# Will this change to a Trainium2 kernel pass its check?

The kernel runs 3 model parts in a row (dino, conformer, roberta) on the 8 cores of one Trainium2 chip. It is written with Tile and Bass and kept as a source tree under src/, which a build step joins into one file. The check builds it, runs it in the instruction-level simulator with the race detector on, and compares the outputs with a reference. The source before the change passes.

## The change

~~~diff
--- a/src/common/home.py
+++ b/src/common/home.py
@@ -18,19 +18,21 @@
                 if rank == 0:
                     for view, queue in zip(pair, (self.nc.sync, self.nc.scalar)):
                         self.apart.add(self.copy_out(view, queue))
-    def copy_out(self, view, queue=None):
-        return (queue or self.nc.sync).dma_start(out=view(self.out), in_=view(self.landed))
+    def copy_out(self, view, queue=None, src=None):
+        return (queue or self.nc.sync).dma_start(out=view(self.out), in_=view(self.landed) if src is None else src)
 class Backlog:
     def __init__(self, exchange):
         self.exchange, self.todo = exchange, []
-    def add(self, home, rows=128):
-        for lo in range(0, home.out.shape[0], rows):
-            self.todo.append((home, lambda t, lo=lo: t[lo : lo + rows, :]))
+    def add(self, home, rows=128, first=0):
+        for lo in range(first, home.out.shape[0], rows):
+            self.add_part(home, lambda t, lo=lo: t[lo : lo + rows, :])
+    def add_part(self, home, view, src=None):
+        self.todo.append(lambda: home.copy_out(view, src=src))
     def run(self, n=1, behind=None):
         now, self.todo = self.todo[:n], self.todo[n:]
         for _, rank in self.exchange.arms(ENG.SP):
             if rank == 0:
-                copies = [home.copy_out(view) for home, view in now]
+                copies = [copy() for copy in now]
                 if behind is not None:
                     follow(self.exchange.tc, copies[0], behind, "a quiet time of the queues begins here")
 
--- a/src/common/stream.py
+++ b/src/common/stream.py
@@ -1,7 +1,7 @@
 from src.common.names import BF16, P, bytes_of
 from src.common.order import follow
 RING = 8
-EASY, STEADY, BRISK = 2, 3, 5
+EASY, STEADY, BRISK = 2, 3, 7
 class Load:
     def __init__(self, name, shape, copies, tile=None):
         self.name, self.shape, self.copies, self.tile = name, list(shape), copies, tile
--- a/src/conformer/mlp_1.py
+++ b/src/conformer/mlp_1.py
@@ -94,5 +94,4 @@
         c.stream.upto(c.wp1.loads[3], depth=BRISK)
         beside()
         c.exchange.sent("p_sent", mlp.parts, block=True)
-    c.areas["x_in"].end()
 
--- a/src/dino/traffic.py
+++ b/src/dino/traffic.py
@@ -1,7 +1,7 @@
 from src.common.exchange import HALF, Transfer, crosses
 from src.common.home import HOME_SENT
 from src.common.names import CORES, DIE, P
-from src.dino.config import G, KH, KN, NC, NEXT_T, TG, output_tile
+from src.dino.config import G, KH, KN, NC, NEXT_D, NEXT_T, TG, output_tile
 from src.dino.plan import FPC, NFC, OUT_CHUNKS
 ATTENTION = (*(f"h{c}" for c in range(NC)), "gotA", "gotB")
 MLP = (
@@ -32,6 +32,12 @@
     to_pair(k, "x2", run(0), run(1))
 def first_run(rank, part):
     return 8 * (rank % 2 ^ part) + G * (rank // 2)
+def late_stores(k, next_x, backlog):
+    rows = DIE * P
+    for j, x in enumerate(next_x):
+        backlog.add_part(k.home, lambda t, j=j: t[j * P : (j + 1) * P, 0:NEXT_D], x[:])
+    backlog.add_part(k.home, lambda t: t[0:rows, NEXT_D:])
+    backlog.add(k.home, first=rows)
 def place(c, landed, rank):
     m0, n, part = OUT_CHUNKS[c]
     first, col = first_run(rank, part), output_tile(m0, rank % 2)
@@ -62,8 +68,16 @@
     acquire = [x[:, cols(side)] for x in next_x for side in range(2)]
     k.exchange.go_in_parts(Transfer(f"next{m0}", sends, acquire, engines=HALF, sent=HOME_SENT), part == 1)
 def send_home(k, behind):
-    chunks = range(len(OUT_CHUNKS))
-    copies = lambda landed, rank: [(0, place(c, landed, rank), k.rows[c][:]) for c in chunks]
-    k.exchange.go(k.home.transfer("rows", copies), behind=behind)
+    def copies(landed, rank):
+        for c, (m0, _, part) in enumerate(OUT_CHUNKS):
+            to, src = place(c, landed, rank), k.rows[c][:]
+            skip = DIE * P - TG * first_run(rank, part) if m0 < KN else 0
+            if skip <= 0:
+                yield 0, to, src
+            elif skip < G * TG:
+                g, skip = divmod(skip, TG)
+                assert g == G - 1
+                yield 0, to[skip:, g, :], src[skip:, g, :]
+    k.exchange.go(k.home.transfer("rows", lambda landed, rank: list(copies(landed, rank))), behind=behind)
     k.exchange.sent(HOME_SENT, [t[:] for t in k.rows], block=True)
 
--- a/src/schedule.py
+++ b/src/schedule.py
@@ -14,7 +14,7 @@
 from src.dino.ln2 import oproj_ln2_gate_up
 from src.dino.plan import Dino
 from src.dino.start import ln1_and_qk
-from src.dino.traffic import open_attention, open_mlp
+from src.dino.traffic import late_stores, open_attention, open_mlp
 from src.roberta.plan import Roberta
 from src.roberta.stages import layers
 from src.roberta.start import prepare
@@ -56,10 +56,11 @@
             self.stream.upto(self.conformer.f1down, behind=self.start.counted, depth=BRISK)
     def run_conformer(self):
         c = self.conformer
-        self.backlog.add(self.dino.home)
+        late_stores(self.dino, c.xs, self.backlog)
         open_early(c)
-        mlp_1(c, self.start, lambda: self.backlog.run(3))
+        mlp_1(c, self.start, lambda: self.backlog.run(4))
         attention(c, lambda: self.backlog.run(2))
+        c.areas["x_in"].end()
         self.roberta = Roberta(self.prog, self.ins[2], self.outs[2])
         open_late(c, self.roberta.x_in)
         convolution(c)
@@ -73,4 +74,5 @@
             self.stream.upto(self.roberta.w[0, "w_up"], depth=STEADY)
     def run_roberta(self):
         layers(self.roberta, self.backlog.run)
+        assert not self.backlog.todo
 
~~~

## Review

The diff moves the end of area x_in from mlp_1 to src/schedule.py after attention, stretches the backlog with partial stores, and adds an assert that backlog.todo is empty. From the schedule.py hunks: in which order do the stages run, and how many backlog copies does each take?

~~~text
$ cat -n src/schedule.py | sed -n '22,80p'
22	    with contextlib.ExitStack() as stack:
23	        schedule = Schedule(Program(tc, stack), ins, outs)
24	        with tc.manual_schedule():
25	            schedule.run_dino()
26	            schedule.run_conformer()
27	            schedule.run_roberta()
28	class Schedule:
29	    def __init__(self, prog, ins, outs):
30	        self.prog, self.ins, self.outs = prog, ins, outs
31	        self.stream, self.backlog = prog.stream, prog.backlog
32	    def run_dino(self):
33	        k = self.dino = Dino(self.prog, self.ins[0], self.outs[0])
34	        k.place_attention()
35	        open_attention(k)
36	        ln1_and_qk(k)
37	        attend(k)
38	        k.place_mlp()
39	        self.conformer = Conformer(self.prog, self.ins[1], self.outs[1])
40	        open_mlp(k, self.conformer.xs)
41	        oproj_ln2_gate_up(k)
42	        rest_of_hidden(k)
43	        self.conformer.plan_loads()
44	        self.conformer.place()
45	        self.conformer.make_constants()
46	        self.stream.upto(self.conformer.f1up, depth=EASY)
47	        self.start = Start(self.conformer)
48	        mlp_down(k, self.conformer.xs, self.beside_down, self.start.turn)
49	    def beside_down(self, i):
50	        if i == 9:
51	            self.start.count_early(0, 1)
52	        if i == 10:
53	            self.start.count_early(2, 3)
54	            bank = self.dino.areas["down_ps"].tile([P, 1024], BF16, "vectors", tag="down")
55	            self.start.normalize(bank)
56	            self.stream.upto(self.conformer.f1down, behind=self.start.counted, depth=BRISK)
57	    def run_conformer(self):
58	        c = self.conformer
59	        self.backlog.add(self.dino.home)
60	        open_early(c)
61	        mlp_1(c, self.start, lambda: self.backlog.run(3))
62	        attention(c, lambda: self.backlog.run(2))
63	        self.roberta = Roberta(self.prog, self.ins[2], self.outs[2])
64	        open_late(c, self.roberta.x_in)
65	        convolution(c)
66	        mlp_2(c, self.roberta.x_in, self.beside_mlp_2)
67	        self.backlog.add(c.home)
68	    def beside_mlp_2(self, what):
69	        if what == "up":
70	            self.stream.upto(self.roberta.w[0, "w_v"], depth=BRISK)
71	            prepare(self.roberta)
72	        elif what == "rows":
73	            self.stream.upto(self.roberta.w[0, "w_up"], depth=STEADY)
74	    def run_roberta(self):
75	        layers(self.roberta, self.backlog.run)
~~~

The lines gave the order: mlp_1, attention, then open_late, convolution and mlp_2, with backlog runs of 3 and 2 before roberta; they did not show what opens or ends the areas near x_in. Where in src are x_in, xs, areas, end() and the backlog runs named?

~~~text
$ grep -rnE 'x_in|\bxs\b|\.end\(\)|backlog|between\(|HOME_SENT|next_x' src
src/dino/down.py:19:def mlp_down(k, next_x, beside, ahead):
src/dino/down.py:37:                hand_over(k, c, next_x)
src/dino/down.py:52:        ps.end()
src/dino/down.py:56:    k.w_down.end()
src/dino/down.py:57:    k.areas["mlp"].end()
src/dino/down.py:58:    k.areas["keep"].end()
src/dino/traffic.py:2:from src.common.home import HOME_SENT
src/dino/traffic.py:8:    "ln2_0", "ln2_1", *(f"hid{c}" for c in range(NFC)), "x2", "rows", HOME_SENT,
src/dino/traffic.py:13:def open_mlp(k, next_x):
src/dino/traffic.py:14:    k.exchange.open([k.h2all[:], k.hid_got[:], k.x2h[:], k.home.landed, *(x[:] for x in next_x)], MLP)
src/dino/traffic.py:49:def hand_over(k, c, next_x):
src/dino/traffic.py:59:                to, src = next_x[core ^ tile], k.rows[c][at : at + size, g, :]
src/dino/traffic.py:62:    acquire = [x[:, cols(side)] for x in next_x for side in range(2)]
src/dino/traffic.py:63:    k.exchange.go_in_parts(Transfer(f"next{m0}", sends, acquire, engines=HALF, sent=HOME_SENT), part == 1)
src/dino/traffic.py:68:    k.exchange.sent(HOME_SENT, [t[:] for t in k.rows], block=True)
src/dino/start.py:22:    k.areas["x_in"].end()
src/dino/start.py:127:        k.areas["x_in"].end(*(f"xt0_{i}" for i in range(3)), *(f"xt{c}" for c in range(1, NC)), "ln1_row")
src/dino/start.py:128:        k.raw_q.end()
src/dino/start.py:129:        k.raw_k.end()
src/dino/start.py:171:        k.raw_v.end()
src/dino/ln2.py:97:        w.end()
src/dino/ln2.py:117:    lease.end()
src/dino/plan.py:10:    Area("x_in", 23),
src/dino/plan.py:38:        x_in, ins, keep = self.areas["x_in"], self.ins, self.areas["keep"]
src/dino/plan.py:41:        self.xt0 = [x_in.tile([P, D // 3], BF16, f"xt0_{i}") for i in range(3)]
src/dino/plan.py:42:        self.xt = [x_in.tile([P, D], BF16, f"xt{c}") for c in range(1, NC)]
src/dino/plan.py:48:        self.ln1_row = x_in.tile([2, D], BF16, "ln1_row")
src/dino/plan.py:51:        self.bias_row, bias_row = lone_row("bias_row", x_in, [row("b_q"), row("b_k"), row("b_v")], HD)
src/dino/attention.py:150:    k.areas["attention"].end()
src/dino/gate_up.py:48:    k.gate[c].end()
src/dino/gate_up.py:49:    k.up[c].end()
src/dino/gate_up.py:63:        k.areas[name].end()
src/schedule.py:31:        self.stream, self.backlog = prog.stream, prog.backlog
src/schedule.py:40:        open_mlp(k, self.conformer.xs)
src/schedule.py:48:        mlp_down(k, self.conformer.xs, self.beside_down, self.start.turn)
src/schedule.py:59:        self.backlog.add(self.dino.home)
src/schedule.py:61:        mlp_1(c, self.start, lambda: self.backlog.run(3))
src/schedule.py:62:        attention(c, lambda: self.backlog.run(2))
src/schedule.py:64:        open_late(c, self.roberta.x_in)
src/schedule.py:66:        mlp_2(c, self.roberta.x_in, self.beside_mlp_2)
(95 lines in all)
~~~

The listing stopped at 40 of 95 lines; it showed hand_over at src/dino/traffic.py:49-63 as sender into next_x, and did not show the conformer's users of x_in. What parts of rows does send_home place, to which ranks and columns does hand_over send, and does the new skip of KN-bounded chunks match it?

~~~text
$ cat -n src/dino/traffic.py | sed -n '1,70p'
1	from src.common.exchange import HALF, Transfer, crosses
2	from src.common.home import HOME_SENT
3	from src.common.names import CORES, DIE, P
4	from src.dino.config import G, KH, KN, NC, NEXT_T, TG, output_tile
5	from src.dino.plan import FPC, NFC, OUT_CHUNKS
6	ATTENTION = (*(f"h{c}" for c in range(NC)), "gotA", "gotB")
7	MLP = (
8	    "ln2_0", "ln2_1", *(f"hid{c}" for c in range(NFC)), "x2", "rows", HOME_SENT,
9	    *sorted({f"next{m0}" for m0, _, _ in OUT_CHUNKS if m0 < KN}),
10	)
11	def open_attention(k):
12	    k.exchange.open([k.h[:], k.gotA[:], k.gotB[:]], ATTENTION)
13	def open_mlp(k, next_x):
14	    k.exchange.open([k.h2all[:], k.hid_got[:], k.x2h[:], k.home.landed, *(x[:] for x in next_x)], MLP)
15	def to_pair(k, sem, *copies):
16	    k.exchange.go(Transfer.across(sem, 1, *copies))
17	def exchange_heads(k):
18	    pattern = "R p (S t) -> S p R t"
19	    k.exchange.all_to_all("gotA", k.gotA[:], k.mixA[:], pattern)
20	    k.exchange.all_to_all("gotB", k.gotB[0 : P // 2], k.mixB[:], pattern)
21	    return k.nc.vector.tensor_copy(k.gotB[P // 2 : P, 0::2, :], k.gotB[0 : P // 2, 1::2, :])
22	def send_hidden(k, c):
23	    f = slice(c * FPC, (c + 1) * FPC)
24	    to_pair(k, f"hid{c}", *((k.hid_got[:, 1 - side, f, :], k.hid[:, side, f, :]) for side in range(2)))
25	def output_runs(side):
26	    return (0, KN, KN * side), (KN, KH - KN, 2 * KN + (KH - KN) * side)
27	def send_residual(k):
28	    def run(i):
29	        m, n, _ = output_runs(0)[i]
30	        first = lambda rank: output_runs(1 - rank % 2)[i][2]
31	        return k.x2h[:, 1, m : m + n], lambda rank: k.x2[:, first(rank) : first(rank) + n, :]
32	    to_pair(k, "x2", run(0), run(1))
33	def first_run(rank, part):
34	    return 8 * (rank % 2 ^ part) + G * (rank // 2)
35	def place(c, landed, rank):
36	    m0, n, part = OUT_CHUNKS[c]
37	    first, col = first_run(rank, part), output_tile(m0, rank % 2)
38	    runs = landed.rearrange("(s p) n -> p s n", p=TG)
39	    return runs[:, first : first + G, col * P : (col + n) * P]
40	def pieces(rank, part):
41	    found = []
42	    for g in range(G):
43	        first = TG * (first_run(rank, part) + g)
44	        for tile in range(NEXT_T // P):
45	            lo, hi = max(first, P * tile), min(first + TG, P * (tile + 1))
46	            if lo < hi:
47	                found.append((tile, lo - P * tile, g, lo - first, hi - lo))
48	    return found
49	def hand_over(k, c, next_x):
50	    m0, n, part = OUT_CHUNKS[c]
51	    if m0 >= KN:
52	        return
53	    cols = lambda side: slice(output_tile(m0, side) * P, (output_tile(m0, side) + n) * P)
54	    def sends(rank):
55	        copies = []
56	        for tile, row, g, at, size in sorted(pieces(rank, part), key=lambda piece: -piece[-1]):
57	            first = tile // DIE * DIE
58	            for core in range(first, first + DIE):
59	                to, src = next_x[core ^ tile], k.rows[c][at : at + size, g, :]
60	                copies.append((core, to[row : row + size, cols(rank % 2)], src))
61	        return sorted(copies, key=lambda copy: not crosses(rank, copy[0]))
62	    acquire = [x[:, cols(side)] for x in next_x for side in range(2)]
63	    k.exchange.go_in_parts(Transfer(f"next{m0}", sends, acquire, engines=HALF, sent=HOME_SENT), part == 1)
64	def send_home(k, behind):
65	    chunks = range(len(OUT_CHUNKS))
66	    copies = lambda landed, rank: [(0, place(c, landed, rank), k.rows[c][:]) for c in chunks]
67	    k.exchange.go(k.home.transfer("rows", copies), behind=behind)
68	    k.exchange.sent(HOME_SENT, [t[:] for t in k.rows], block=True)
~~~

The diff's late_stores and skip use G, KN, NEXT_D, TG, DIE and OUT_CHUNKS. What are the values of these names, and where are they defined in src?

~~~text
$ grep -rnE '\b(G|KH|KN|NC|NEXT_D|NEXT_T|TG|NFC|FPC|OUT_CHUNKS|DIE|CORES|P|HALF|T|D)\b.* = |def output_tile|def crosses|return .*(core|m0|rank)|OUT_CHUNKS =|BRISK|HOME_SENT' src
src/dino/traffic.py:2:from src.common.home import HOME_SENT
src/dino/traffic.py:8:    "ln2_0", "ln2_1", *(f"hid{c}" for c in range(NFC)), "x2", "rows", HOME_SENT,
src/dino/traffic.py:31:        return k.x2h[:, 1, m : m + n], lambda rank: k.x2[:, first(rank) : first(rank) + n, :]
src/dino/traffic.py:34:    return 8 * (rank % 2 ^ part) + G * (rank // 2)
src/dino/traffic.py:61:        return sorted(copies, key=lambda copy: not crosses(rank, copy[0]))
src/dino/traffic.py:63:    k.exchange.go_in_parts(Transfer(f"next{m0}", sends, acquire, engines=HALF, sent=HOME_SENT), part == 1)
src/dino/traffic.py:68:    k.exchange.sent(HOME_SENT, [t[:] for t in k.rows], block=True)
src/dino/config.py:2:T = 1152
src/dino/config.py:4:D = 1536
src/dino/config.py:12:G = 2
src/dino/config.py:13:TG = TL // G
src/dino/config.py:16:KH = KT // 2
src/dino/config.py:19:NC = len(CHUNKS)
src/dino/config.py:22:NEXT_T, NEXT_D = 1024, 1024
src/dino/config.py:23:KN = NEXT_D // P // 2
src/dino/config.py:29:def output_tile(m, side):
src/dino/start.py:2:from src.common.stream import BRISK, EASY, STEADY
src/dino/start.py:133:        k.stream.upto(k.gate[1], depth=BRISK)
src/dino/ln2.py:3:from src.common.stream import BRISK, EASY, STEADY
src/dino/ln2.py:18:        return bank[:, (m - m0) * TG : (m - m0 + 1) * TG]
src/dino/ln2.py:94:    k.stream.upto(k.up[3], depth=BRISK)
src/dino/ln2.py:98:    k.stream.upto(k.w_down.loads[5], depth=BRISK)
src/dino/plan.py:27:NFC = FH // FC
src/dino/plan.py:28:FPC = FC // P
src/dino/plan.py:31:OUT_CHUNKS = ((0, 2, 0), (0, 2, 1), (2, 2, 0), (2, 2, 1), (4, 2, 0), (4, 2, 1))
src/dino/ln1.py:6:HALF = KT // 2
src/schedule.py:4:from src.common.stream import BRISK, EASY, STEADY
src/schedule.py:56:            self.stream.upto(self.conformer.f1down, behind=self.start.counted, depth=BRISK)
src/schedule.py:70:            self.stream.upto(self.roberta.w[0, "w_v"], depth=BRISK)
src/common/home.py:4:HOME_SENT = "home_sent"
src/common/home.py:13:        return Transfer(sem, sends, acquire=[part(self.landed)], sent=HOME_SENT)
src/common/stream.py:4:EASY, STEADY, BRISK = 2, 3, 5
src/common/names.py:7:P = 128
src/common/names.py:8:CORES = 8
src/common/names.py:9:DIE = 4
src/common/exchange.py:7:HALF = 8
src/common/exchange.py:11:    return PhysicalAddress.from_phys(logical_to_physical_core_id(logical), node_id=arm.pa.node_id)
src/common/exchange.py:12:def crosses(a, b):
src/common/exchange.py:46:        return cls(sem, lambda rank: [(rank ^ distance, of(dst, rank), of(src, rank)) for dst, src in copies], **how)
src/common/exchange.py:48:        return sum(self.count(a, to) for a in range(CORES) for to, _, _ in self.table[a] if to == rank)
(65 lines in all)
~~~

The greps gave T 1152, G 2, NEXT_D 1024, DIE 4 and P 128; KH and TL stayed unresolved to numbers, and src/dino/traffic.py:59 showed that core c holds tile c^i in next_x[i]. For the moved end of x_in, which conformer lines place areas, name x_in or xs, and end areas?

~~~text
$ grep -rnE 'Area\(|x_in|\bxs\b|\.end\(|Areas|above|areas\[|open_early|open_late|exchange\.open|beside\(' src/conformer
src/conformer/norm.py:6:    return Moments(c.prog, c.areas["work"], chunks, EPS, at_once=at_once)
src/conformer/norm.py:8:    rows = c.areas["rows"].tile([P, D], BF16, f"rows_{name}", tag="rows")
src/conformer/traffic.py:17:def open_early(c):
src/conformer/traffic.py:19:    c.exchange.open(recv, EARLY)
src/conformer/traffic.py:20:def open_late(c, next_x):
src/conformer/traffic.py:22:    c.exchange.open([*recv, next_x[:, 1, :], c.home.landed], LATE)
src/conformer/mlp_1.py:14:        shares = self.c.xs[j][:].rearrange("p (side share n) -> p share side n", side=2, share=2)
src/conformer/mlp_1.py:27:        c.vec.make(0, bank, c.consts.ident, c.areas["parameters"])
src/conformer/mlp_1.py:31:        self.own.normalize(run_of(0, FIRST_TURN[0][0]), c.xs[0][:, run_of(0, FIRST_TURN[0][0])])
src/conformer/mlp_1.py:41:    with c.areas["mlp"] as c.ph:
src/conformer/mlp_1.py:47:            return turns[j].normalize(slice(0, D), c.xs[j][:])
src/conformer/mlp_1.py:54:        c.diag = c.areas["taps"].tile([P, TAPS * NT, P], BF16, "diag")
src/conformer/mlp_1.py:63:        start.own.in_step(of_tile(c.xs[0]), FIRST_TURN, first, begun=True)
src/conformer/mlp_1.py:82:        c.along.make_half_selectors(c.areas["parameters"])
src/conformer/mlp_1.py:85:        c.f1up.end()
src/conformer/mlp_1.py:89:        save_rest = mlp.down_own_whole("b_f1down", c.xs[0])
src/conformer/mlp_1.py:90:        c.f1down.end()
src/conformer/mlp_1.py:95:        beside()
src/conformer/mlp_1.py:97:    c.areas["x_in"].end()
src/conformer/mlp.py:54:                        beside()
src/conformer/mlp.py:60:            done.end(*runners)
src/conformer/project.py:45:    c.wk.end()
src/conformer/project.py:46:    c.wq.end()
src/conformer/project.py:58:    c.wv.end()
src/conformer/guard.py:54:            soft = RowSoftmax(nc, c.areas["work"], *(t[:] for t in s), scale=Q_SCALE)
src/conformer/mlp_2.py:10:    with c.areas["mlp"] as c.ph:
src/conformer/mlp_2.py:18:        beside("up")
src/conformer/mlp_2.py:20:        c.f2up.end()
src/conformer/mlp_2.py:27:        c.f2down.end()
src/conformer/mlp_2.py:30:        beside("rows")
src/conformer/mlp_2.py:34:        c.areas[name].end()
src/conformer/mlp_2.py:50:        load.end()
src/conformer/plan.py:11:    Area("parameters", 9, whole=True),
src/conformer/plan.py:12:    Area("keep", 31, whole=True),
src/conformer/plan.py:13:    Area("x_in", 8),
src/conformer/plan.py:14:    Area("work", 1, whole=True),
src/conformer/plan.py:15:    Area("rows", 4, bufs=2),
src/conformer/plan.py:16:    Area("taps", 18),
src/conformer/plan.py:17:    Area("mlp", 20),
src/conformer/plan.py:18:    Area("attention", 38),
(62 lines in all)
~~~

The lines showed src/conformer/mlp_1.py:97 ending x_in and src/conformer/plan.py:11-18 declaring areas of parameters 9, keep 31, x_in 8, work 1, rows 4, taps 18, mlp 20 and attention 38. Following those: where are the xs tiles made?

~~~text
$ cat -n src/conformer/plan.py | sed -n '1,75p'
1	import concourse.bass as bass
2	from src.common.arena import Area
3	from src.common.constants import ones_at
4	from src.common.names import ALU, BF16, CORES, F32, P
5	from src.common.program import Layer
6	from src.common.stream import Load, Weight, fill, weight
7	from src.common.vectors import ColumnBlocks, RowVectors
8	from src.conformer.config import D, EPS, HALO, HALO_TILES, NT, SLOTS, TAPS
9	from src.conformer.traffic import STEP_SLOTS
10	AREAS = (
11	    Area("parameters", 9, whole=True),
12	    Area("keep", 31, whole=True),
13	    Area("x_in", 8),
14	    Area("work", 1, whole=True),
15	    Area("rows", 4, bufs=2),
16	    Area("taps", 18),
17	    Area("mlp", 20),
18	    Area("attention", 38),
19	    Area("conv", 9),
20	    Area("singles", banks=4, bufs=4),
21	    Area("doubles", banks=4, bufs=2),
22	)
23	ALONG_FREE = ("b_f1down", "b_v", "b_o", "b_pw2", "b_f2down")
24	VECTOR_BLOCKS = (
25	    ("g_f1", "b_f1"),
26	    ("b_q", "b_k", "g_a", "b_a", "g_c", "b_c", "b_pw1", "g_dw", "b_dw"),
27	    ("b_f1up", "g_f2", "b_f2", "b_f2up", "taps"),
28	)
29	def xor(rank, s):
30	    other = rank + CORES
31	    for bit in (1, 2, 4):
32	        if s & bit:
33	            other = other + bit - rank // bit % 2 * (2 * bit)
34	    return other % CORES
35	class Conformer(Layer):
36	    def __init__(self, prog, ins, out):
37	        super().__init__(prog, "conformer", AREAS, ins, out)
38	        self.diagonals = 0
39	        self.xs = [self.areas["x_in"].tile([P, D], BF16, f"x_{j}") for j in range(SLOTS)]
40	    def plan_loads(self):
41	        w = lambda name, per, **how: weight(name, self.ins[name], per, **how)
42	        self.f1up, self.f1down, self.wk, self.wq = w("w_f1up", 1), w("w_f1down", 2), w("w_k", 2), w("w_q", 2)
43	        self.wv, self.wp1, self.wp2, self.f2up, self.f2down = (
44	            w("w_v", 2), w("w_pw1", 1, pieces=2), w("w_pw2", 2), w("w_f2up", 1), w("w_f2down", 2)
45	        )
46	        head = lambda s: self.ins["w_o"][bass.ds(xor(self.prog.rank, s) * P, P), :]
47	        slots = [Load(f"w_o{s}", [P, 1, D], lambda t, s=s: [(t[:, 0], head(s))]) for s in range(CORES)]
48	        self.wo = Weight("w_o", slots, 1)
49	        spread = lambda name: lambda t: [(t[:], self.ins[name][:].partition_broadcast(P))]
50	        self.out_rows = {name: Load(name, [P, D], spread(name)) for name in ("g_out", "b_out")}
51	        slots = self.wo_loads = [slots[s] for s in STEP_SLOTS]
52	        late = (*slots, self.wp1, self.wp2, self.f2up, self.f2down, *self.out_rows.values())
53	        self.stream.plan(*self._vectors(), self.f1up, self.f1down, self.wk, self.wq, self.wv, *late)
54	    def _vectors(self):
55	        ins, area = self.ins, self.areas["parameters"]
56	        self.vec = ColumnBlocks(self.nc, ins, *((names, P) for names in VECTOR_BLOCKS))
57	        self.along = RowVectors(self.nc, {n: ins[n] for n in ALONG_FREE})
58	        rot = self.rot_in = area.tile([P, 2, 64], BF16, "rot_in")
59	        rotary = fill("rotary", rot, *((rot[:, i, :], ins[n][:, :]) for i, n in enumerate(("cos", "sin"))))
60	        loads = [*self.vec.loads(area), rotary, self.along.load(area)]
61	        return [load.on(self.nc.scalar) for load in loads]
62	    def place(self):
63	        keep = self.areas["keep"]
64	        self.h = [keep.tile([P, NT, P], BF16, f"h{j}") for j in range(SLOTS)]
65	        self.part = {j: keep.tile([P, 2, 512], BF16, f"part{j}") for j in (1, 2, 3)}
66	        self.q_recv, self.k_recv, self.mix_recv = (keep.tile([P, CORES, P], BF16, f"{t}_recv") for t in ("q", "k", "mix"))
67	        self.v_recv = keep.tile([P, CORES, P + 2], BF16, "v_recv")
68	        self.x = keep.tile([P, D], F32, "x")
69	        self.pre = keep.tile([P, D], F32, "pre")
70	        sides = lambda name: [keep.tile([P, 2, b - a, HALO], BF16, f"{name}{a}") for a, b in HALO_TILES]
71	        self.halo_recv, self.edges = sides("halo_recv"), sides("edge")
72	    def acc(self, name, dtype=F32):
73	        return self.areas["singles"].tile([P, 512 if dtype == F32 else 1024], dtype, name, tag="single")
74	    def acc2(self, name):
75	        return self.areas["doubles"].tile([P, 1024], F32, name, tag="double")
~~~

The diff moves the end() of area x_in, reads xs through the backlog and raises BRISK against RING. How do ring loads and follow work in src/common?

~~~text
$ grep -rnE 'def |class |RING|depth|behind' src/common/stream.py
3:RING = 8
5:class Load:
6:    def __init__(self, name, shape, copies, tile=None):
10:    def on(self, engine):
13:    def place(self, sbuf):
18:    def end(self):
21:def fill(name, tile, *copies):
23:class Weight:
24:    def __init__(self, name, loads, per, reads=0):
27:    def __call__(self, k, lo=0, n=None):
38:    def tiles(self):
40:    def end(self):
43:def weight(name, src, per, packed=False, reads=0, pieces=1):
53:class Stream:
54:    def __init__(self, tc, sbuf):
56:        self.sems = [tc.alloc_semaphore(f"stream{i}") for i in range(RING)]
59:    def plan(self, *weights):
62:    def hold(self, inst):
64:    def upto(self, weight, behind=None, depth=RING):
65:        self._run(self.todo.index(weight.loads[-1]) + 1, behind, depth)
66:    def run_kib(self, kib, behind=None, depth=RING):
71:        self._run(n, behind, depth)
72:    def _run(self, n, behind, depth):
74:            self._issue(self.todo.pop(0), self.held if behind is None else behind, depth)
75:            behind = self.held = None
76:    def _issue(self, load, behind, depth):
77:        sem = self.sems[self.issued % RING]
83:        if behind is not None:
84:            follow(self.tc, section, behind, "the stream moves on behind this")
87:        if depth < RING and len(self.sections) >= depth:
88:            follow(self.tc, section, self.sections[-depth], "leave room for instructions and exchanges")
~~~

The plan showed x_in holding the xs tiles for SLOTS, but not their addresses; the stream lines showed BRISK as an ordering depth below RING 8. From home.copy_out under exchange.arms: how are the branch copies made and guarded?

~~~text
$ grep -rnE . src/common/home.py
1:from src.common.exchange import Transfer
2:from src.common.names import BF16, ENG
3:from src.common.order import Apart, follow
4:HOME_SENT = "home_sent"
5:class Home:
6:    def __init__(self, exchange, layer, out):
7:        self.exchange, self.nc = exchange, exchange.nc
8:        self.out = out[:, :]
9:        self.landed = exchange.nc.dram_tensor(f"{layer}_landed", list(out.shape), BF16)[:, :]
10:        self.apart = Apart(exchange.tc, "no two stores write the same part of the output")
11:    def transfer(self, sem, copies, part=lambda landed: landed):
12:        sends = lambda rank: copies(self.landed, rank)
13:        return Transfer(sem, sends, acquire=[part(self.landed)], sent=HOME_SENT)
14:    def store(self, *views):
15:        for i in range(0, len(views), 2):
16:            pair = views[i : i + 2]
17:            for _, rank in self.exchange.arms(*(ENG.SP, ENG.Activation)[: len(pair)]):
18:                if rank == 0:
19:                    for view, queue in zip(pair, (self.nc.sync, self.nc.scalar)):
20:                        self.apart.add(self.copy_out(view, queue))
21:    def copy_out(self, view, queue=None):
22:        return (queue or self.nc.sync).dma_start(out=view(self.out), in_=view(self.landed))
23:class Backlog:
24:    def __init__(self, exchange):
25:        self.exchange, self.todo = exchange, []
26:    def add(self, home, rows=128):
27:        for lo in range(0, home.out.shape[0], rows):
28:            self.todo.append((home, lambda t, lo=lo: t[lo : lo + rows, :]))
29:    def run(self, n=1, behind=None):
30:        now, self.todo = self.todo[:n], self.todo[n:]
31:        for _, rank in self.exchange.arms(ENG.SP):
32:            if rank == 0:
33:                copies = [home.copy_out(view) for home, view in now]
34:                if behind is not None:
35:                    follow(self.exchange.tc, copies[0], behind, "a quiet time of the queues begins here")
~~~

The earlier lines left open where the bytes of area x_in lie, since src/conformer/plan.py:2 takes Area from src.common.arena. How does that file lay areas out?

~~~text
$ grep -rnE '[a-z]' src/common/arena.py
1:from concourse.tile import free_sbuf_bytes_per_partition
2:from src.common.names import BANK, BANKS, F32, bytes_of
4:class Space:
5:    def __init__(self, size):
6:        self.free = [(0, size)]
7:    def take(self, n, high=False):
8:        gaps = reversed(self.free) if high else self.free
9:        gap = next((g for g in gaps if g[1] - g[0] >= n), None)
10:        if gap is None:
11:            return None
12:        first, end = gap
13:        at = end - n if high else first
14:        i = self.free.index(gap)
15:        self.free[i : i + 1] = [g for g in ((first, at), (at + n, end)) if g[0] < g[1]]
16:        return at
17:    def give(self, at, n):
18:        self.free = sorted([*self.free, (at, at + n)])
19:        joined = []
20:        for first, end in self.free:
21:            if joined and joined[-1][1] == first:
22:                joined[-1] = (joined[-1][0], end)
23:            else:
24:                joined.append((first, end))
25:        self.free = joined
26:class Memory:
27:    def __init__(self, pool, size, grain):
28:        self.pool, self.grain, self.space = pool, grain, Space(size)
29:        self.taken = {}
30:        self.tags = 0
31:    def grains(self, n):
32:        return -(-n // self.grain) * self.grain
33:    def take(self, n, who, high=False):
34:        n = self.grains(n)
35:        at = self.space.take(n, high)
36:        if at is None:
37:            raise MemoryError(f"{who} wants {n} bytes; free: {self.space.free}; taken:\n{self.map()}")
38:        self.taken[at] = n, who
39:        return at
40:    def give(self, at):
41:        n, _ = self.taken.pop(at)
(119 lines in all)
~~~

The lines of home.py answered the branch part: src/common/home.py:29-35 issues copies on SP where rank is 0. Of placement, arena.py:7-16 takes first-fit gaps when high is false and line 37 raises MemoryError; they did not show what Area end does. For the assert behind layers(self.roberta, self.backlog.run), named in the diff and schedule.py:75: how often does src/roberta/stages.py call it?

~~~text
$ cat -n src/roberta/stages.py | sed -n '1,72p'
1	from src.common.arena import BankQueue
2	from src.common.home import HOME_SENT
3	from src.common.names import ALU
4	from src.roberta.config import NL
5	from src.roberta.steps import Steps
6	from src.roberta.traffic import open_block
7	FIRST = """
8	    TA0 cA0@a kA0 TA1 cA1@a qA0 kA1 TA2 cA2@a qA1 kA2 TA3 cA3@a columns qA2 kA3 qA3 KeA0@a KeA1@a QeA0 QeA1
9	    VA0 VA1 TB0 cB0 TB1 cB1@a TB2 cB2 TB3 cB3@a VA2 VA3 VeA@a kB0 kB1 kB2 kB3 KeB0@a KeB1@a qB0 qB1 qB2 qB3
10	    QeB1 QeB0 VB0 VB1 SA1 MA1 SA0 MA0 VB2 VB3 mTA1 mcA1@a VeB@a STA1 PA1 SB0 mTA0 mcA0 STA0 PA0 MB0
11	    PVA1 DA1 mTB0 mcB0 PVA0 xTA1 xcA1@a DA0 STB0 xTA0 xcA0@a PB0 rsA SB1 RA1 OA10 OA11 uA1@a RA0 OA0 OA1 uA0@a
12	    MB1 mTB1 mcB1 PVB0 DB0 STB1 PB1 xTB0 xcB0@a rsB RB1 PVB1 DB1 aA1
13	    norm_columns xTB1 xcB1@a OB10 OB11 gelu uB1@a RB0 OB0 OB1 uB0@a aA0 w16@v gA nA0 z2@A1 z2@A0 tA0 nA1 tA1 eA4@a tA2 eA0 eA6
14	    eA1 eA7 eA2 eA3 upA eA5@a yA0 yA1 yA2 geA4 geA5 geA6 geA0 geA1 geA7 yA3 geA12 geA8 geA9 geA2 geA3 geA13
15	    geA10 geA14 geA15 geA11
16	"""
17	ATTENTION = """
18	    fuB1 VA0 QA2 QA0 KA2 VA1 KA0 VA2 QA1 KA1 QA3 QeA0@a faB0 faB1 {after_B} fgB@p fnB0 ftB0 fnB1 VA3 ftB1 feB4@a
19	    KA3 ftB2 frB@p feB5@a KeA1@a feB0 feB1 VB0 feB2 feB3 feB6 feB7 KB2 KB3 VeA KB0 KB1 QeA1 KeB1 VB1 SA1 KeA0@a
20	    KeB0@a MA1 SA0 MA0 VB2 RA0 QB0 QB1 QeB0@a VB3 VeB@a mTA1 mTA0 mcA0 mcA1@a SB0 MB0 STA0 PA0 STA1 PA1 QB2 mTB0
21	    mcB0 PVA0 DA0 QB3 QeB1@a PVA1 DA1 xTA0 xcA0@a STB0 PB0 SB1 xTA1 xcA1 OA0 RA1 OA1 uA0@a OA10 OA11 uA1@a MB1
22	    mTB1 mcB1 PVB0 DB0 STB1 PB1 RB1 xTB0 xcB0@a z1 PVB1 DB1 aA0 {after_A} z1 xTB1 xcB1@a RB0 aA1 gA@p nA0 nA1
23	    OB10 OB11 gelu uB1@a OB0 OB1 {warm} tA0 tA1 tA2 eA0 uB0 eA1 eA6 eA2 eA7 eA4@a eA5@a eA3 upA yA0 geA0 geA1 geA2 geA3
24	    yA1 geA4 yA2 geA8 geA9 geA5 geA10 yA3 geA11 geA6 geA7 geA12 geA13 geA14 geA15
25	"""
26	def ffn(k, steps, layer, store):
27	    if layer == 0:
28	        k.areas["x_in"].end()
29	        k.areas["raw"].end()
30	        scratch = k.consts.scratch[:, 0:1]
31	        k.nc.gpsimd.tensor_tensor(out=scratch, in0=scratch, in1=scratch, op=ALU.add)
32	    steps("w10 rA aB0 aB1 gB nB0 nB1" if layer == 0 else "w14 rA aB0 aB1 gB@p nB0 nB1")
33	    steps("DNA0 DNA1 tB0 eB0 eB1 eB2 eB3 tB1 tB2 eB4 eB5 eB6 eB7 DNA2")
34	    steps.ffn.up(1, range(0, 2))
35	    steps("DNA3 fuA0 fuA1 rB")
36	    steps.ffn.up(1, range(2, 4))
37	    steps("w6")
38	    if layer == 0:
39	        store(4)
40	    steps.ffn.up_pipeline(1, range(4, 9))
41	    steps("faA0 faA1 fgA@p fnA0 fnA1 frA@p")
42	    steps.ffn.up(1, range(9, 10))
43	    steps.ffn.up_pipeline(1, range(10, 15))
44	    steps.ffn.up(1, range(15, 16))
45	    steps("exp dnB0 dnB1 dnB2 dnB3 fuB0 ftA0 feA0 feA1 feA2 feA3 ftA1 ftA2 feA4@a feA5@a feA6@a feA7@a")
46	    steps("dnB10 dnB11 dnB12 dnB13")
47	def last_ffn(k, steps, store):
48	    steps("rA aB0 aB1 gB@p nB0 nB1")
49	    steps("dnA0 dnA1 dnA2 dnA3 fuA0 tB0 eB0 eB1 eB2 eB3 tB1 tB2 eB4 eB5 eB6 eB7")
50	    steps("dnA10 dnA11 dnA12 dnA13 fuA1 rB faA0 faA1 fgA@p")
51	    store(8, k.last_pe)
52	    steps.norm(1, 0).finish_half()
53	    steps.ffn.up(1, range(0, 1))
54	    steps.ffn.up_pipeline(1, range(1, 15))
55	    steps.ffn.up(1, range(15, 16))
56	    steps("exp_ln dnB0 dnB1 dnB2 dnB3 fuB0 dnB20 dnB21 dnB22 dnB23 fuB2 faB0 dnB30 dnB31 dnB32 dnB33 fuB3 faB2 faB3")
57	    steps("fgB@x")
58	    steps.norm(1, 1).finish_half()
59	def layers(k, store):
60	    k.banks = BankQueue(k.arena.psum)
61	    open_block(k)
62	    k.spread_rows()
63	    steps = None
64	    for layer in range(NL):
65	        steps = Steps(k, layer, steps)
66	        if layer == 0:
67	            steps(FIRST)
68	        else:
69	            k.banks.order()
70	            after_B, after_A, warm = ("w16@v", "w16@v", "z2@A0 z2@A1") if layer == 1 else ("w16@v", "w12@v", "z3")
71	            steps(ATTENTION.format(after_A=after_A, after_B=after_B, warm=warm))
72	        if layer < NL - 1:
~~~

The memory question stays open. The other hazard follows from home.py:31-33: the new SBUF reads of xs stand in an exchange.arms branch of rank 0, and x_in's bytes are reused later. From src/common/exchange.py: how do arms and received or sent parts order these reads?

~~~text
$ cat -n src/common/exchange.py | sed -n '48,127p'
48	        return sum(self.count(a, to) for a in range(CORES) for to, _, _ in self.table[a] if to == rank)
49	    def leaving(self, rank):
50	        return sum(self.count(rank, to) for to, _, _ in self.table[rank])
51	    def count(self, a, b):
52	        return self.engines or WHOLE_COUNTS[a, b]
53	class Exchange:
54	    def __init__(self, tc, stack):
55	        self.tc, self.nc = tc, tc.nc
56	        self.stack = stack.enter_context(contextlib.ExitStack())
57	        self.sems, self.leaving, self.unannounced = {}, {}, {}
58	    def open(self, shared, sems):
59	        assert not any(map(any, self.leaving.values())), "sends whose sources nobody has waited for"
60	        assert not self.unannounced, "sends that nobody has announced"
61	        assert len(set(sems)) == len(sems)
62	        self.stack.close()
63	        block = self.tc.collective(
64	            replica_groups=GROUPS, shared_outs=shared, sems=len(sems), alternate_barrier_sems=True
65	        )
66	        self.cc = self.stack.enter_context(block)
67	        self.sems = dict(zip(sems, self.cc.sems, strict=True))
68	        self.leaving = {}
69	    def arms(self, *engines):
70	        for arm in self.tc.SwitchCoreId(list(engines), n=NODE):
71	            yield arm, arm.logical % CORES
72	    def go(self, *transfers, announce=True, behind=None):
73	        uneven = [t for t in transfers if announce and len(set(t.counts)) > 1]
74	        for arm, rank in self.arms(ENG.Pool):
75	            sends = []
76	            for t in transfers:
77	                for (to, dst, src), lanes in zip(t.table[rank], t.lanes[rank], strict=True):
78	                    sends.append(self._send(arm, to, dst, src, t, lanes))
79	            if behind is not None and sends:
80	                follow(self.tc, sends[0], behind, "leave the queues to what has been sent")
81	            for t in uneven:
82	                if t.counts[rank]:
83	                    self.cc.wait_entry_barrier(synchronizes=[])
84	                    self._arrival(t, t.counts[rank])
85	        for t in transfers:
86	            if t.sent:
87	                left = self.leaving.setdefault(t.sent, [0] * CORES)
88	                for rank in range(CORES):
89	                    left[rank] += t.leaving(rank)
90	            if announce and t not in uneven:
91	                self._arrival(t, t.counts[0])
92	    def _send(self, arm, to, dst, src, transfer, lanes):
93	        pa = core_of_rank(arm, to)
94	        return self.cc.remote_dma(
95	            dst,
96	            src,
97	            remote_sem=self.sems[transfer.sem],
98	            pid=pa.pnc,
99	            routing_id=pa.rid,
100	            dma_engine_mask=engine_mask(arm, to, lanes),
101	            local_sem=self.sems[transfer.sent] if transfer.sent else None,
102	        )
103	    def _arrival(self, transfer, count):
104	        self.cc.wait_inc(self.sems[transfer.sem], count, acquire=transfer.acquire)
105	    def go_in_parts(self, transfer, last):
106	        self.go(transfer, announce=False)
107	        self.unannounced.setdefault(transfer.sem, []).append(transfer)
108	        if last:
109	            self.arrived(*self.unannounced.pop(transfer.sem))
110	    def arrived(self, *transfers):
111	        sem, acquire = self.sems[transfers[0].sem], [ap for t in transfers for ap in t.acquire]
112	        counts = [sum(t.counts[rank] for t in transfers) for rank in range(CORES)]
113	        if len(set(counts)) == 1:
114	            return self.cc.wait_inc(sem, counts[0], acquire=acquire)
115	        for _, rank in self.arms(ENG.Pool):
116	            if counts[rank]:
117	                self.cc.wait_entry_barrier(synchronizes=[])
118	                self.cc.wait_inc(sem, counts[rank], acquire=acquire)
119	    def sent(self, name, srcs, block=False):
120	        counts = self.leaving.pop(name)
121	        wait = lambda n: self.cc.wait_inc(self.sems[name], n, acquire_for_writing=srcs, block_collective=block)
122	        if len(set(counts)) == 1:
123	            return wait(counts[0])
124	        for _, rank in self.arms(ENG.Pool):
125	            if counts[rank]:
126	                wait(counts[rank])
127	    def all_to_all(self, sem, dst, src, pattern):
~~~

exchange.py:69-71 makes arms a SwitchCoreId; go, arrived and sent count per rank, so uneven send_home counts are foreseen, and arrivals acquire the tiles; how a read in one arm is released was not shown. The last hazard is memory: which conformer lines load weights, take the attention area or set sizes while x_in now stays?

~~~text
$ grep -rnE 'upto\(|run_kib|beside|areas\["(attention|taps|conv|mlp)"\]|^(D|T|F|NT|SLOTS|STEP_SLOTS|FH|H|HD)\b.* = |def attention|def mlp_1|wait_for|x_in' src/conformer
src/conformer/traffic.py:7:STEP_SLOTS = (4, 5, 6, 7, 3, 2, 1, 0)
src/conformer/config.py:2:D = 1024
src/conformer/config.py:3:NT = D // P
src/conformer/config.py:6:SLOTS = 4
src/conformer/mlp_1.py:39:def mlp_1(c, start, beside):
src/conformer/mlp_1.py:41:    with c.areas["mlp"] as c.ph:
src/conformer/mlp_1.py:54:        c.diag = c.areas["taps"].tile([P, TAPS * NT, P], BF16, "diag")
src/conformer/mlp_1.py:62:                c.stream.upto(c.wo_loads[-1], depth=BRISK)
src/conformer/mlp_1.py:94:        c.stream.upto(c.wp1.loads[3], depth=BRISK)
src/conformer/mlp_1.py:95:        beside()
src/conformer/mlp_1.py:97:    c.areas["x_in"].end()
src/conformer/mlp.py:40:    def down_others(self, sent, beside=None):
src/conformer/mlp.py:53:                    if beside and not half and i < 2:
src/conformer/mlp.py:54:                        beside()
src/conformer/mlp.py:58:            if beside:
src/conformer/project.py:60:    c.stream.upto(c.wp1.loads[5], behind=stored, depth=BRISK)
src/conformer/mlp_2.py:8:def mlp_2(c, next_x, beside):
src/conformer/mlp_2.py:10:    with c.areas["mlp"] as c.ph:
src/conformer/mlp_2.py:18:        beside("up")
src/conformer/mlp_2.py:30:        beside("rows")
src/conformer/plan.py:13:    Area("x_in", 8),
src/conformer/plan.py:39:        self.xs = [self.areas["x_in"].tile([P, D], BF16, f"x_{j}") for j in range(SLOTS)]
src/conformer/conv.py:48:    with c.areas["conv"] as c.ph:
src/conformer/conv.py:63:        c.stream.upto(c.f2down, behind=shared, depth=BRISK)
src/conformer/conv.py:79:        c.areas["taps"].end()
src/conformer/attention.py:100:def attention(c, beside):
src/conformer/attention.py:101:    with c.areas["attention"] as c.ph:
src/conformer/attention.py:113:            c.stream.upto(c.wp2, behind=last, depth=BRISK)
src/conformer/attention.py:114:            beside()
~~~

The grep answered in part: weights are loaded at mlp_1.py:62 and 94, project.py:60 and attention.py:113, and the attention area opens at attention.py:101; addresses and weight sizes were not shown, so memory stays open. Handover geometry is closed on read lines, given TG; backlog count, SBUF reads in one arm and BRISK 7 are open. Does the changed kernel pass the check?

## Verdict

1. The change stores rows 0-511, columns 0-1023 from core 0's xs instead of landed, and send_home skips that block.
2. Geometry: traffic.py:54-60 puts tile j into next_x[j] on core 0, with the output_tile columns that place uses. With TG 72 (likely, 1152/16), the straddling run is first_run 6: 512-432=80, so g=1 and skip=8, and the assert holds. The views read landed outside the skipped block. Closed, given TG.
3. Counts: exchange.py:72-91 and 119-126 work per rank, so uneven sends are covered.
4. Arrival: lines 103-118 acquire the next_x columns, which likely orders the SP reads; the release of a DMA read in one arm was not read, so it stays open.
5. Backlog: 4 tiles, 1 strip and 5 row blocks replace 9 items. run(4), run(2), store(4) and store(8) take 18; conformer rows likely add 8, leaving none. Single calls in attention and of store were not fully shown. Open, weighed small.
6. Memory weighs most: x_in holds 8 units through attention.py:101, whose area is 38; mlp's 20 and f1up, f1down end earlier. No map was seen, so a MemoryError is open, but likely it fits.
7. BRISK 7 stays below RING 8, and stream.py:87 only orders sections; a cycle is unlikely, but open.

Forecast: passes.

## The check

~~~text
tile_stack_dino_conformer_roberta_b.py: 48 modules, 3616 lines
Relative error of output 0 in the simulator: 2.994e-03
Relative error of output 1 in the simulator: 4.661e-03
Relative error of output 2 in the simulator: 7.072e-03
1 passed
~~~

## What the pass rests on

The kernel passed with relative errors of 2.994e-03, 4.661e-03 and 7.072e-03, so the open hazards did not fire. The late stores read xs as SBUF sources, and in the change x_in ends after run(4) in mlp_1. From Area in src/common/arena.py: what does end() do to the tiles and to their bytes?

~~~text
$ cat -n src/common/arena.py | sed -n '40,119p'
40	    def give(self, at):
41	        n, _ = self.taken.pop(at)
42	        self.space.give(at, n)
43	    def map(self):
44	        return "\n".join(f"  {at:6d} {n:6d} {who}" for at, (n, who) in sorted(self.taken.items()))
45	    def place(self, at, shape, dtype, name, bufs=1, tag=None):
46	        self.tags += 1
47	        return self.pool.tile(shape, dtype, name=name, tag=tag or f"{name}.{self.tags}", bufs=bufs, offset=at)
48	class Arena:
49	    def __init__(self, tc, stack):
50	        size = free_sbuf_bytes_per_partition(tc) // GRAIN * GRAIN
51	        self.sbuf = Memory(stack.enter_context(tc.sbuf_pool(name="sbuf", bufs=1)), size, GRAIN)
52	        self.psum = Memory(stack.enter_context(tc.psum_pool(name="psum", bufs=1)), BANK * BANKS, BANK)
53	    def areas(self, layer, *areas):
54	        return {a.name: Lease(self.psum if a.banks else self.sbuf, layer, a) for a in areas}
55	class Area:
56	    def __init__(self, name, kib=0, banks=0, whole=False, bufs=1):
57	        self.name, self.banks, self.whole, self.bufs = name, banks, whole, bufs
58	        self.size = BANK * banks or 1024 * kib
59	class Ring:
60	    def __init__(self, at, size, bufs, tag):
61	        self.at, self.size, self.bufs, self.tag = at, size, bufs, tag
62	class Lease:
63	    def __init__(self, memory, layer, area):
64	        self.memory, self.area, self.name = memory, area, f"{layer} {area.name}"
65	        self.rings, self.used, self.at = {}, 0, None
66	    def tile(self, shape, dtype, name, tag=None, bufs=None):
67	        tag, bufs = tag or name, bufs or self.area.bufs
68	        if tag not in self.rings:
69	            size = self.memory.grains(bytes_of(shape, dtype))
70	            self.memory.tags += 1
71	            self.rings[tag] = Ring(self._take(size * bufs, tag), size, bufs, f"{self.name}.{tag}.{self.memory.tags}")
72	        ring = self.rings[tag]
73	        assert bytes_of(shape, dtype) <= ring.size, f"{name}: larger than the first tile of {ring.tag}"
74	        return self.memory.place(ring.at, shape, dtype, name, ring.bufs, ring.tag)
75	    def _take(self, n, tag):
76	        self.used += n
77	        if self.used > self.area.size:
78	            raise MemoryError(f"{self.name}: {self.used} bytes with {tag}, its plan says {self.area.size}")
79	        if not self.area.whole:
80	            return self.memory.take(n, f"{self.name}.{tag}")
81	        if self.at is None:
82	            self.at = self.memory.take(self.area.size, self.name)
83	        return self.at + self.used - n
84	    def end(self, *tags):
85	        if self.area.whole:
86	            assert not tags, "it ends as a whole"
87	            self.memory.give(self.at)
88	            self.rings, self.used, self.at = {}, 0, None
89	            return
90	        for tag in tags or list(self.rings):
91	            ring = self.rings.pop(tag)
92	            self.used -= ring.size * ring.bufs
93	            self.memory.give(ring.at)
94	    def __enter__(self):
95	        return self
96	    def __exit__(self, kind, *_):
97	        if kind is None:
98	            self.end()
99	class BankQueue:
100	    def __init__(self, psum):
101	        self.psum, self.at = psum, psum.take(BANK * BANKS, "banks")
102	        self.free = list(range(BANKS))
103	        self.held = {}
104	    def bank(self, shape, dtype=F32, n=1):
105	        free = self.free
106	        starts = [b for b in free if n == 1 or (b % 2 == 0 and b + 1 in free)]
107	        first = min(starts, key=lambda b: max(free.index(b + i) for i in range(n)))
108	        for i in range(n):
109	            free.remove(first + i)
110	        t = self.psum.place(self.at + BANK * first, shape, dtype, f"b{first}")
111	        self.held[id(t)] = (t, range(first, first + n))
112	        return t
113	    def release(self, t):
114	        self.free.extend(self.held.pop(id(t))[1])
115	    def order(self):
116	        ((_, (held,)),) = self.held.values()
117	        self.free.sort(key=lambda b: (b // 2 != held // 2, b))
118	    def end(self):
119	        assert not self.held
~~~

arena.py:84-93 shows that end() returns the bytes to the first-fit space and leaves the tile object as it was, so a late xs read stays expressible. Following pool.tile with offset at arena.py:47: what does the library say of a tile that is read after an overlapping tile was placed?

~~~text
$ grep -rnE '[Rr]eleased|after release|waiting for tile slot|potentially conflicting|auto.?release|overlap' lib/concourse
(library or docs, not printed)
~~~

The grep pointed to lib/concourse/tile_rust.pyi:75 and 101, which only name a _released flag, and its other hits did not show what a late read meets. From the pages on Tile in docs: what do they say of a later tile that takes the same offset?

~~~text
$ grep -rnE 'offset=|[Rr]elease|slot' docs
(library or docs, not printed)
~~~

docs/SKILL.md:167 pointed to pool.tile with offset for tiles that are never live together, without the rule for a late read. What do the lines in lib/concourse/tile_rust.pyi that name offset or release say of tiles that share bytes?

~~~text
$ grep -rnE 'offset.*(tile|byte)|releas|same bytes|shar(e|ing).*byte|stale|older tile|earlier tile|later tile' lib/concourse/tile_rust.pyi
(library or docs, not printed)
~~~

The grep pointed to the bare signature of generate_releases at lib/concourse/tile_rust.pyi:729-731; the rule for a late read was not shown. Read there: does a tile on the same bytes wait on a late read?

~~~text
$ cat -n lib/concourse/tile_rust.pyi | sed -n '722,762p'
(library or docs, not printed)
~~~

The stub lines did not show the rule for a late read of a reused tile; it stays likely, not seen. By counts read: run(4) takes the four xs tiles, run(2) the strip and one row block, store(4) comes in roberta. The order in late_stores therefore keeps the xs reads ahead of x_in's end. What happens when they come last?

late_stores queues the four xs stores first, so run(4) in mlp_1 issues every one of them before c.areas["x_in"].end() in run_conformer. Moved behind the strip and the five row blocks, they reach store(4) in src/roberta/stages.py, after x_in's bytes went back to the first-fit space and were likely placed again. A later tile on those bytes then likely waits for a tile whose last read stands after it in program order, and `tc.manual_schedule()` in src/schedule.py:24 makes SP keep the written order, so Tile's scheduler likely finds a wait for a tile slot that never ends.

~~~diff
--- a/src/dino/traffic.py
+++ b/src/dino/traffic.py
@@ -34,10 +34,10 @@
     return 8 * (rank % 2 ^ part) + G * (rank // 2)
 def late_stores(k, next_x, backlog):
     rows = DIE * P
+    backlog.add_part(k.home, lambda t: t[0:rows, NEXT_D:])
+    backlog.add(k.home, first=rows)
     for j, x in enumerate(next_x):
         backlog.add_part(k.home, lambda t, j=j: t[j * P : (j + 1) * P, 0:NEXT_D], x[:])
-    backlog.add_part(k.home, lambda t: t[0:rows, NEXT_D:])
-    backlog.add(k.home, first=rows)
 def place(c, landed, rank):
     m0, n, part = OUT_CHUNKS[c]
     first, col = first_run(rank, part), output_tile(m0, rank % 2)
~~~

Tile's scheduler likely reports a deadlock at the build, a wait for a tile slot on bytes of x_in that a late store on SP still reads, before any core runs.

~~~text
tile_stack_dino_conformer_roberta_b.py: 48 modules, 3616 lines
E   concourse.bass_interp.DeadlockException: Deadlock detected!
E   Tile raw_18986 (needed by I-18987, InstDMACopy from src/common/vectors.py:76) is waiting for a slot of tag 'roberta raw.raw.649' of pool 'sbuf' (bufs=1); live tiles on the bytes of that tag's free slots: x_0_2659, x_1_2660, x_2_2661, x_3_2662.
E   If tiles on the same bytes must be live at the same time, give one of them other bytes, for example with offset= or a larger ring window.
Core 0 deadlocked waiting for tile slot raw_18986 (space=SB, bytes=1048576, tag=Some("roberta raw.raw.649_sbuf_95")) in I-18987
(cores stuck: [0]; every core's waits and its program are in check.log)
1 failed
~~~

## Why

In src/dino/traffic.py, late_stores queues the four reads of x_0 to x_3 first, so run(4) in mlp_1 issues them before run_conformer ends x_in and makes Roberta. With these stores moved behind the strip and the five row blocks, run(4) and run(2) took those six, leaving the reads for store(4) in src/roberta/stages.py. Tile's scheduler then stopped at the build: tile raw_18986 waited for a slot on bytes where x_0 to x_3 were still live. This bears out the queue order; it does not isolate the moved end of x_in, the arrival waits, the skip in send_home or BRISK 7. In these runs, the kernel held with the reads of x_0 to x_3 ahead of roberta, and failed with stores reading them behind a roberta tile on their bytes.

Read before the verdict: src/schedule.py:22-80, src/dino/traffic.py:1-70, src/conformer/plan.py:1-75, src/roberta/stages.py:1-72, src/common/exchange.py:48-127.
